# Will this change to a Trainium2 kernel pass its check?

The kernel runs 3 model parts in a row (gemma, jetmoe, whisper) on the 8 cores of one Trainium2 chip. It is written with Tile and Bass and kept as a source tree under src/, which a build step joins into one file. The check builds it, runs it in the instruction-level simulator with the race detector on, and compares the outputs with a reference. The source before the change passes.

## The change

~~~diff
--- a/src/common/plan.py
+++ b/src/common/plan.py
@@ -31,8 +31,10 @@
 }
 DENSE = {"w": (110592, 24576), "hid": (143232, 11264), "x": (188416, 19712)}
 WHISPER = {
-    "remote": (0, 32768),
-    "first": (32768, 57344),
+    "remote": (24576, 32768),
+    "first": (57344, 16384),
+    "second": (0, 24576),
+    "third": (73728, 16384),
     "memT": (90112, 15360),
     "late": (106496, 28672),
     "early": (135168, 8064),
@@ -46,7 +48,7 @@
     "gain": (2, 3), "y": (2, 3), "row_y": 1, "row_x": 1, "sum_y": 0, "sum_x": 6, "x1T": 0, "r2": 6,
     "w_gate": (4, 2), "w_up": (5, 3),
     "w_gate_piped": (0, 2, 4), "w_up_piped": (1, 3, 5),
-    "y2": (6, 5), "row_z": (0, 0, 0, 1), "sum_z": (7, 2, 7, 0),
+    "part": (6, 1, 5), "y2": (2, 2, 2, 7), "row_z": 0, "sum_z": (7, 7, 7, 0),
 }
 DOWN_BANKS = ((0, 3), (3, 3), (6, 3), (9, 3), (12, 2), (14, 2))
 CUT_BANKS = ({"vector": 0, "scalar": 1}, {"vector": 2, "scalar": 3}, {"vector": 4}, {"scalar": 5})
@@ -64,10 +66,11 @@
 }
 KV_BANKS = [2, 3, 4]
 KV_BANKS_BESIDE_SCORES = [6, 7]
-check_apart([JETMOE[r] for r in ("ws", "early", "late")], [GEMMA[r] for r in ("hid0", "h2", "wo")])
-check_apart([WHISPER[r] for r in ("first", "memT", "early")], [JETMOE[r] for r in ("recv", "ws", "keep")])
+FIRST = ("first", "second", "third")
+check_apart([JETMOE[r] for r in ("ws", "early", "late")], [GEMMA[r] for r in ("hid0", "h2", "hid3", "wo")])
+check_apart([WHISPER[r] for r in (*FIRST, "memT", "early")], [JETMOE[r] for r in ("recv", "ws", "keep")])
 check_apart([JETMOE[r] for r in ("mine0", "mine2")], [*DENSE.values(), *(WHISPER[r] for r in WHISPER)])
-check_apart([WHISPER[r] for r in ("remote", "first", "memT", "early")], DENSE.values())
+check_apart([WHISPER[r] for r in ("remote", *FIRST, "memT", "early")], DENSE.values())
 check_apart([JETMOE["x"], JETMOE["next"]], [*DENSE.values(), *(WHISPER[r] for r in WHISPER if r != "x")])
 assert GEMMA_Y == JETMOE["x"] and JETMOE["next"] == WHISPER["x"]
 
--- a/src/gemma/config.py
+++ b/src/gemma/config.py
@@ -8,6 +8,7 @@
 FF = 9216
 FC = FF // N_CORES
 NG = 3
+NF = 9
 EPS = 1e-6
 ROOT_D = 1.0 / 48.0
 CAP = 50.0
@@ -15,7 +16,8 @@
 BIG = 3.0e38
 def input_shard_spec():
     return {
-        **cut("w_q w_k w_v w_o w_gate w_up w_down", None, EIGHT),
+        **cut("w_q w_k w_v w_o w_gate w_up", None, EIGHT),
+        **cut("w_down", EIGHT, None),
         **cut("g_a2 g_m g_m2", EIGHT),
     }
 
--- a/src/gemma/loads.py
+++ b/src/gemma/loads.py
@@ -1,7 +1,7 @@
 import concourse.bass as bass
 from src.common.base import N_CORES, P
 from src.common.stream import in_steps, row, runs, tiles_of, whole
-from src.gemma.config import COLS, KD, NT
+from src.gemma.config import COLS, D, KD, NT
 from src.gemma.plan import gate_up_columns
 def rest(k, which):
     w, pieces = k.w_rest[which], []
@@ -43,13 +43,11 @@
         loads.append(main_rows(k, name, w, slice(384 * g, 384 * (g + 1)), 8))
     k.stream.load(f"ld_gu{g}", loads, after=after)
 def load_down(k, places):
-    rows = k.ins["w_down"].rearrange("(n i p) c -> n p i c", p=P, i=2)
-    loads = []
+    rows, loads = tiles_of(k.ins["w_down"]), []
     for region, count in places:
         for _ in range(count):
-            n = len(k.w_down) // 2
-            w = k.tile(region, f"w_down{n}", [P, 2, COLS])
-            k.w_down += [w[:, 0, :], w[:, 1, :]]
-            loads.append(whole(w, rows[n]))
+            n = len(k.w_down)
+            k.w_down.append(k.tile(region, f"w_down{n}", [P, D]))
+            loads.append(whole(k.w_down[n], rows[:, n, :]))
     k.stream.load(f"ld_down{len(k.w_down)}", loads)
 
--- a/src/gemma/mlp.py
+++ b/src/gemma/mlp.py
@@ -1,6 +1,7 @@
 from src.common.base import ACTF, ALU, N_CORES, P, SP, ts
-from src.common.matmul import accumulate, accumulate_in_parts
-from src.gemma.config import COLS, D, KD, NG
+from src.common.evacuate import copy
+from src.common.matmul import accumulate
+from src.gemma.config import COLS, D, KD, NF
 from src.gemma.norm import add_residual, scale, weigh
 def operands(k, name, g, t, j):
     f = P * (3 * g + j)
@@ -19,12 +20,11 @@
     nc.vector.tensor_tensor(out=gate[:], in0=ps["w_gate"][:], in1=r2, op=ALU.mult)
     nc.scalar.activation(out=gelu[:], in_=gate[:], func=ACTF.Gelu_apprx_tanh)
     nc.vector.tensor_tensor(out=up[:], in0=ps["w_up"][:], in1=r2, op=ALU.mult)
-    h = k.hid_mine[n % len(k.hid_mine)]
-    nc.vector.tensor_tensor(out=h[:], in0=gelu[:], in1=up[:], op=ALU.mult)
+    nc.vector.tensor_tensor(out=k.hid[t, g][:], in0=gelu[:], in1=up[:], op=ALU.mult)
 def gate_up_pipeline(k, g, t, n):
     nc, names = k.nc, ("w_gate", "w_up")
     ps = {name: k.bank(name + "_piped", [P, 3, P], turn=n) for name in names}
-    gate, gelu, up, h = k.gate, k.gelu[n % 2], k.up[n % 2], k.hid_mine[n % len(k.hid_mine)]
+    gate, gelu, up, h = k.gate, k.gelu[n % 2], k.up[n % 2], k.hid[t, g]
     pe, dve, act = range(3)
     read = [*(k.w_all[name, g] for name in names), *k.w_rest.values(), k.h_main[t], k.h_rest[t]]
     r2 = k.r2[:, t : t + 1, :].to_broadcast([P, 3, P])
@@ -44,16 +44,24 @@
         s.wait(nc.vector, activated, s.mark(scaled_up, dve, [ps["w_up"], k.r2]))
         hidden = nc.vector.tensor_tensor(out=h[:], in0=gelu[:], in1=up[:], op=ALU.mult)
         s.mark(hidden, dve, [gelu, up, h])
-def send_hidden(k, g, t, n):
-    k.ex_hid.gather(k.hid[t, g][:], k.hid_mine[n % len(k.hid_mine)][:])
-ORDER = [(g, r, j) for g in range(NG) for r in range(N_CORES) for j in range(3)]
-LAST_GROUP = (NG - 1) * N_CORES * 3
-SHARE_BEHIND, FINISH_BEHIND = 8, 60
-CUTS = ((LAST_GROUP,), (LAST_GROUP, LAST_GROUP + SHARE_BEHIND), (SHARE_BEHIND,), (SHARE_BEHIND, FINISH_BEHIND))
+FINISH_BEHIND, SUM_BEHIND, SHARE_BEHIND = 3, 5, 6
 def down(k, t):
+    part = k.y_part[t % 2]
+    if t > 1:
+        k.ex_out.release(part)
+    for owner in range(N_CORES):
+        if owner in (FINISH_BEHIND, SUM_BEHIND, SHARE_BEHIND):
+            yield
+        ps = k.bank("part", [P, COLS], turn=N_CORES * t + owner)
+        cols = ts(owner, COLS)
+        last = accumulate(k.nc, ps[:], [(k.hid[t, n // 3][:, n % 3, :], k.w_down[n][:, cols]) for n in range(NF)])
+        if t == 0 and owner == 0:
+            k.hidden_used = last
+        copy(k.nc, ("vector", "scalar")[owner % 2], part[:, owner, :], ps[:])
+    k.ex_out.scatter(k.y_parts[t][:], part[:], "R p S c -> S p R c")
+def total(k, t):
     y = k.bank("y2", [P, COLS], turn=t)
-    pairs = [(k.hid[t, g][:, r, j, :], k.w_down[9 * r + 3 * g + j]) for g, r, j in ORDER]
-    yield from accumulate_in_parts(k.nc, y[:], pairs, CUTS[t])
+    accumulate(k.nc, y[:], [(k.const.ident[:], k.y_parts[t][:, r, :]) for r in range(N_CORES)])
     weigh(k, t, "z", y[:], k.g_m2[:], k.zg[t][:])
 def finish(k, t):
     add_residual(k, t, "z", k.y_mine[t][:], k.zg[t][:], k.x1[:, t, :])
@@ -61,7 +69,7 @@
 def send_residual(k, t):
     k.ex_out.gather(k.y_all[t][:], k.x1[:, t, :])
 def send_unscaled(k, t):
-    k.ex_out.gather(k.zg_all[:], k.zg[t][:])
+    k.ex_last.gather(k.zg_all[:], k.zg[t][:])
 def finish_here(k, t, first):
     y, zg = (tile[:].rearrange("p r c -> p (r c)") for tile in (k.y_all[t], k.zg_all))
     r = scale(k, t, "z")
--- a/src/gemma/order.py
+++ b/src/gemma/order.py
@@ -10,7 +10,7 @@
 from src.gemma.config import COLS, D, KD, NG, NT
 from src.gemma.loads import load_attention, load_columns, load_down, load_first_group, load_gate_up
 from src.gemma.mlp import (
-    down, finish, finish_here, gate_up, gate_up_pipeline, send_hidden, send_residual, send_unscaled, store,
+    down, finish, finish_here, gate_up, gate_up_pipeline, send_residual, send_unscaled, store, total,
 )
 from src.gemma.norm import make_gain, make_row_gain, share
 from src.gemma.oproj import mlp_input, mlp_scale, output_projection, residual
@@ -99,8 +99,8 @@
     residual(k, 2)
     share(k, 1, "x")
 def first_group(k):
-    k.free("hid0", "hid1", "hid2", "hid3")
-    k.hid = {(t, g): k.tile(f"hid{t}", f"hid{t}{g}", [P, N_CORES, 3, P]) for t in range(NT) for g in range(NG)}
+    k.free("hid3")
+    k.hid = {(t, g): k.tile("hid3", f"hid{t}{g}", [P, 3, P]) for t in range(NT) for g in range(NG)}
     s = [mlp_scale(k, t) for t in range(NT)]
     u = [gate_up(k, 0, t, t) for t in range(NT)]
     run(u[0], 1)
@@ -113,66 +113,65 @@
     mlp_input(k, 3)
     play((u[1], 1), s[0], u[0], (u[1], 1), (s[1], 1), (u[1], 1), s[1], u[1], (u[2], 3), (s[2], 1))
     k.ex.settle()
-    k.ex_hid = Exchange(k.net, [tile[:] for tile in k.hid.values()], sends=12, lanes=5, stream="hid")
     load_gate_up(k, 2, None)
     k.free("wo")
-    load_down(k, [("wo", 8)])
-    send_hidden(k, 0, 0, 0)
-    send_hidden(k, 0, 1, 1)
-    play((u[3], 1), s[2], u[2])
-    send_hidden(k, 0, 2, 2)
-    play((u[3], 1), (s[3], 1), (u[3], 1), s[3], u[3])
-    send_hidden(k, 0, 3, 3)
+    load_down(k, [("wo", 2)])
+    play((u[3], 1), s[2], u[2], (u[3], 1), (s[3], 1), (u[3], 1), s[3], u[3])
     k.free("w0")
-    load_down(k, [("w0", 21)])
+    load_down(k, [("w0", 5), ("hid3", 2)])
 def other_groups(k):
     for n in range(NT, NG * NT):
         g, t = divmod(n, NT)
-        if n >= len(k.hid_mine):
-            k.ex_hid.release(k.hid_mine[n % len(k.hid_mine)])
         gate_up_pipeline(k, g, t, n)
-        send_hidden(k, g, t, n)
         if n == 7:
-            k.free("w1")
-            load_down(k, [("w1", 7)])
             yield
 def output(k, first):
-    k.free("w2", "wr")
+    k.free("h2", "hid0", "w1", "w2", "wr")
     k.y_mine = [k.tile("w2", f"y_mine{t}", [P, COLS]) for t in range(NT - 1)]
     k.row["z"] = k.tile("w2", "row_z", [P, P], F32)
     k.y_all = [k.tile("w2", f"y{t}", [P, N_CORES, COLS], at=GEMMA_Y[0] - GEMMA["w2"][0] + t * 2 * D) for t in range(NT)]
-    k.zg = [k.tile("wr", f"zg{t}", [P, COLS], F32) for t in range(NT - 1)] + [k.tile("wr", "zg3", [P, COLS])]
-    k.zg_all = k.tile("wr", "zg_all", [P, N_CORES, COLS])
-    k.rows["z"] = k.tile("wr", "rows_z", [P, P], F32)
-    k.ex_out = Exchange(k.net, [tile[:] for tile in (*k.y_all, k.rows["z"], k.zg_all)], sends=9, lanes=9, stream="out")
+    places = (("w1", None), ("wr", None), ("hid0", None), ("h2", 8192))
+    k.y_parts = [k.tile(r, f"y_parts{t}", [P, N_CORES, COLS], at=at) for t, (r, at) in enumerate(places)]
+    k.y_part = [k.tile(r, f"y_part{n}", [P, N_CORES, COLS], at=at) for n, (r, at) in enumerate((("h2", 12800), ("wr", None)))]
+    k.zg = [k.tile("w1", f"zg{t}", [P, COLS], F32) for t in range(NT - 1)] + [k.tile("h2", "zg3", [P, COLS], at=17408)]
+    k.rows["z"] = k.tile("hid0", "rows_z", [P, P], F32)
+    written = [tile[:] for tile in (*k.y_parts, *k.y_all, k.rows["z"])]
+    k.ex_out = Exchange(k.net, written, sends=12, lanes=9, stream="out")
     products = [down(k, t) for t in range(NT)]
-    k.hidden_sent = next(products[0])
-    run(products[1], 1)
+    run(products[0])
     yield
-    run(products[0])
     for t in (1, 2, 3):
+        run(products[t], 1)
+        if t > 1:
+            finish(k, t - 2)
+        run(products[t], 1)
+        total(k, t - 1)
         run(products[t], 1)
         share(k, t - 1, "z")
         if t == 1:
-            k.ex_hid.settle()
             k.ex.settle()
         if t == 2:
             send_residual(k, 3)
         if t == 3:
-            finish(k, 0)
-            finish(k, 1)
             k.ex_out.release(k.x1)
+            k.free("wr")
+            k.zg_all = k.tile("wr", "zg_all", [P, N_CORES, COLS])
+            k.ex_last = Exchange(k.net, [k.zg_all[:]], sends=1, lanes=1, stream="last")
         yield
-        if t == 3:
-            run(products[t], 1)
-            finish(k, 2)
         run(products[t])
     yield
+    finish(k, 2)
+    yield
+    total(k, 3)
     share(k, 3, "z")
     send_unscaled(k, 3)
     yield
-    yield from finish_here(k, 3, first)
+    columns = finish_here(k, 3, first)
+    run(columns, 1)
     k.ex_out.settle()
+    k.ex_last.settle()
+    yield
+    run(columns)
 def handed(k):
     return Handed([tile[:].rearrange("p r c -> p (r c)") for tile in k.y_all])
 
--- a/src/gemma/plan.py
+++ b/src/gemma/plan.py
@@ -19,7 +19,6 @@
     lay("keep", F32, sx=[P, NT], sx_eps=[P, NT], ra=[P, NT], r2=[P, NT, P], diag=[P, P], gate=[P, 3, P])
     lay("keep", F32, st=(2, [P, 8]), shares=(NT, [P, 8]), r=(NT, [P, 8]))
     lay("keep", x1T=(NT, [P, 2, P]), x1rT=(NT, [16, 2, P]), gelu=(2, [P, 3, P]), up=(2, [P, 3, P]))
-    lay("keep", hid_mine=(5, [P, 3, P]))
     k.row = {n: k.tile("keep", f"row_{n}", [P, P], F32) for n in "yx"}
     k.rows = {n: k.tile("keep", f"rows_{n}", [P, P], F32) for n in "yx"}
     k.w_rest = {name: k.tile("wr", f"{name}_rest", [P, 2, FC]) for name in ("w_gate", "w_up")}
--- a/src/jetmoe/config.py
+++ b/src/jetmoe/config.py
@@ -34,8 +34,8 @@
     + [(16, 3, 12, 4), (19, 2, 12, 4), (21, 1, 12, 4)]
 )
 SPENT_FROM = len(DOWN) - RING
-RING_PARTS = (0, 2, 6, RING, 2 * N_PIECES + len(DOWN))
-BESIDE = dict(dmas=4, flight=6)
+RING_AT = (3, 4, 5, 6, 7, 8, 0, 1, 2, 9, 10)
+RING_PARTS = (0, 6, 7, RING, 2 * N_PIECES + len(DOWN))
 COMPLETE = (9, 11, 14, 14)
 SEND_BEHIND = COMPLETE[1]
 FSJ = FSL // 16
--- a/src/jetmoe/loads.py
+++ b/src/jetmoe/loads.py
@@ -1,16 +1,16 @@
 import concourse.bass as bass
 from src.common.base import P, ts
 from src.common.stream import in_steps, runs, tiles_of, whole
-from src.jetmoe.config import BESIDE, DOWN, E, FSJ, N_PIECES, ND, OWN, PIECE, RING, RING_PARTS, TB
+from src.jetmoe.config import DOWN, E, FSJ, N_PIECES, ND, OWN, PIECE, RING_PARTS, TB
 def load_shared(k):
     slices = [in_steps(k.ws[:, n], runs(k.ins[name], ND), 4)[1] for n, name in enumerate(("w_sg", "w_su"))]
-    k.stream.load("shared", [([k.ws], slices[0] + slices[1])], flight=BESIDE["flight"])
+    k.stream.load("shared", [([k.ws], slices[0] + slices[1])])
 def load_shared_down(k):
     k.stream.load("shared_down", [whole(k.wsd, runs(k.ins["w_sd"], FSJ))])
 def load_routed(k, part, after=None):
     pieces = weight_pieces(k.ins)
     lo, hi = RING_PARTS[part], RING_PARTS[part + 1]
-    k.stream.load(f"routed{part}", [(k.ring, pieces[lo:hi])], after=after, **(BESIDE if hi < RING else {}))
+    k.stream.load(f"routed{part}", [(k.ring, pieces[lo:hi])], after=after)
 def load_small(k):
     nc, ins = k.nc, k.ins
     k.space.lay(k, "early", gT16=[P, ND], gates_own=[OWN, E])
--- a/src/jetmoe/order.py
+++ b/src/jetmoe/order.py
@@ -29,9 +29,10 @@
     place_tiles(k)
     load_small(k)
     load_shared(k)
+    load_routed(k, 0)
     make_constants(k)
 def prefetch(k, after):
-    load_routed(k, 0, after)
+    load_routed(k, 1, after)
     k.nc.scalar.preload_act_table(ACTF.Silu)
     make_zeros(k, "late")
 def receive(k, handed):
@@ -59,13 +60,14 @@
     between()
     transpose_half(k, b, 1, "scalar")
     gather_tile(k, b)
-def last_tiles(k):
+def third_tile(k):
     sum_squares(k, 0)
     gather_tile(k, 2)
     transpose_half(k, 2, 0, "vector")
     transpose_half(k, 2, 1, "scalar")
     sum_squares(k, 1)
     norm_scales(k, 0)
+def last_tile(k):
     gather_tile(k, 3)
     for b in (2, 3):
         sum_squares(k, b)
--- a/src/jetmoe/plan.py
+++ b/src/jetmoe/plan.py
@@ -3,7 +3,7 @@
 from src.common.sections import Signals
 from src.common.stream import Ring
 from src.jetmoe.config import (
-    batch_width, BATCHES, CAP, D, DSL, E, FSJ, FSL, N_BANKS, N_GROUPS, ND, NEXT_D, NF, OWN, PIECE, RING, STRIDE, T,
+    batch_width, BATCHES, CAP, D, DSL, E, FSJ, FSL, N_BANKS, N_GROUPS, ND, NEXT_D, NF, OWN, PIECE, RING_AT, STRIDE, T,
     TB,
 )
 MINE1 = 16384
@@ -24,7 +24,7 @@
     lay("keep", hs=(2, [P, FSL]), s_send=[P, TB, DSL], wsd=[P, FSJ, DSL])
     k.junk = k.tile("keep", "junk", [P, D], at=KEEP_JUNK)
     lay("early", gates=[P, TB, E])
-    k.ring = Ring(k.tc, [k.tile("ring", f"ring{i}", [P, PIECE]) for i in range(RING)])
+    k.ring = Ring(k.tc, [k.tile("ring", f"ring{i}", [P, PIECE], at=2 * PIECE * at) for i, at in enumerate(RING_AT)])
     lay("hs_all", hs_all=[P, FSJ, T])
     lay("next", x_next=[P, NEXT_D])
     k.y_recv = [k.tile("recv", f"y_recv{i}", [P, 2, batch_width(i)]) for i in batches]
--- a/src/schedule.py
+++ b/src/schedule.py
@@ -23,20 +23,20 @@
     run(mlp)
     jetmoe.route(j, 0)
     run(tail, 1)
-    jetmoe.prefetch(j, after=g.hidden_sent)
+    jetmoe.prefetch(j, after=g.hidden_used)
     jetmoe.receive(j, gemma.handed(g))
     for t in range(3):
         run(tail, 1)
-        if t == 0:
-            jetmoe.load_routed(j, 1)
-        else:
+        if t > 0:
             jetmoe.route(j, t)
     run(tail, 1)
     jetmoe.tile_ahead(j, 0, between=lambda: run(tail, 1))
     jetmoe.tile_ahead(j, 1)
     run(tail, 1)
+    jetmoe.third_tile(j)
+    run(tail, 1)
     jetmoe.load_routed(j, 2, after=g.last_sum)
-    jetmoe.last_tiles(j)
+    jetmoe.last_tile(j)
     run(tail)
     jetmoe.connect(j)
     for t in range(4):
--- a/src/whisper/loads.py
+++ b/src/whisper/loads.py
@@ -3,7 +3,8 @@
 from src.whisper.config import CW, D, IN_FLIGHT, LAST, LATE_IN_FLIGHT, NC, NF, NK, NM, UP
 def vectors(k):
     k.space.lay(k, "first", rowsA=[2, D], b_qkv=[1, 3, CW], b_ck=[1, 320])
-    k.space.lay(k, "first", rowsB=[4, D], rowsO=[3, CW], b_cv=[1, 320], b_cq=[1, CW], b_up=[1, UP])
+    k.space.lay(k, "first", rowsO=[3, CW], b_cv=[1, 320], b_cq=[1, CW], b_up=[1, UP])
+    k.space.lay(k, "second", rowsB=[4, D])
     def rows(tile, names):
         return [tile], [(tile[n : n + 1], row(k.ins[s][:])) for n, s in enumerate(names.split())]
     qkv = [k.b_qkv], [(k.b_qkv[:, n], row(k.ins["b_" + s][:])) for n, s in enumerate("qkv")]
@@ -15,10 +16,10 @@
     heads, own = (2, [P, 5, 320]), [P, NK, CW]
     first, rest = vectors(k)
     k.mem = [k.tile("first", "mem0", [P, D])]
-    k.space.lay(k, "first", w_ck=heads, w_qkv=(3, own))
-    k.mem += [k.tile("first", f"mem{f}", [P, D]) for f in range(1, NF)]
-    k.space.lay(k, "first", w_cv=heads, w_cq=own)
-    k.space.lay(k, "first", w_oO=[P, NC, CW], w_oC=[P, 2, CW])
+    k.space.lay(k, "first", w_ck=heads)
+    k.space.lay(k, "second", w_qkv=(3, own), w_oO=[P, NC, CW], w_oC=[P, 2, CW])
+    k.mem += [k.tile("second" if f < 4 else "third", f"mem{f}", [P, D]) for f in range(1, NF)]
+    k.space.lay(k, "third", w_cv=heads, w_cq=own)
     memr = tiles_of(ins["mem"])
     wck, wcv = runs(ins["w_ck"], NK), runs(ins["w_cv"], NK)
     wo = ins["w_o"][:, :].rearrange("(i r) c -> r i c", r=320)
--- a/src/whisper/order.py
+++ b/src/whisper/order.py
@@ -38,7 +38,7 @@
     rows_sent = yield
     load_frames(k, rows_sent)
     k.nc.scalar.preload_act_table_set("natural_log_exp_and_others")
-    make_zeros(k, "first")
+    make_zeros(k, "second")
     keep_warm(k, 9, 7)
     core_registers(k)
     constants(k)
--- a/src/whisper/vectors.py
+++ b/src/whisper/vectors.py
@@ -13,7 +13,7 @@
     nc.vector.memset(k.second[:, 1:2], 1.0)
     k.eps = k.tile("first", "eps", [P, 1], F32)
     nc.vector.memset(k.eps[:], EPS)
-    k.space.lay(k, "first", QA=[P, 120], QB=[P, 120], QC=[P, 120])
+    k.space.lay(k, "third", QA=[P, 120], QB=[P, 120], QC=[P, 120])
     for t in (k.QA, k.QB, k.QC):
         nc.vector.memset(t[:], 0.0)
 def more_constants(k):
@@ -29,7 +29,8 @@
     k.mark["cleared"] = k.nc.gpsimd.memset(k.OUT[:], 0.0)
 def row_tables(k):
     pool = k.nc.gpsimd
-    k.space.lay(k, "first", sel=[120, 2, 128], tok=[120, 2, T], tokC=[120, TC])
+    k.space.lay(k, "third", sel=[120, 2, 128], tok=[120, 2, T])
+    k.tokC = k.tile("first", "tokC", [120, TC])
     pool.memset(k.sel[:], 1.0)
     pool.memset(k.tok[:], 0.0)
     pool.memset(k.tokC[:], 0.0)
~~~

## Review

The change moves and splits regions of whisper, moves tiles of gemma and ring slots of jetmoe, replaces the hidden gather by a scatter of partial products, and reorders loads. What do the region tables, the bank table and the disjointness checks of src/common/plan.py look like before the change?

~~~text
$ cat -n src/common/plan.py | sed -n '1,80p'
1	from src.common.arena import check_apart
2	CONST = (210688, 2304)
3	GEMMA = {
4	    "h2": (0, 18432),
5	    "hid0": (18432, 18432),
6	    "hid1": (36864, 18432),
7	    "hid2": (55296, 18432),
8	    "hid3": (73728, 18432),
9	    "wo": (92160, 9216),
10	    "wr": (101376, 9216),
11	    "w0": (110592, 24576),
12	    "w1": (135168, 24576),
13	    "w2": (159744, 24576),
14	    "keep": (184320, 26368),
15	}
16	GEMMA_Y = (162176, 18432)
17	JETMOE = {
18	    "ring": (0, 90112),
19	    "hs_all": (90112, 11264),
20	    "mine2": (105472, 1024),
21	    "mine0": (159744, 1536),
22	    "xT": (110592, 16384),
23	    "recv": (126976, 8192),
24	    "rows": (135168, 8064),
25	    "ws": (143232, 11264),
26	    "early": (154496, 5248),
27	    "x": (162176, 18432),
28	    "late": (180608, 3712),
29	    "keep": (184320, 23808),
30	    "next": (208128, 2560),
31	}
32	DENSE = {"w": (110592, 24576), "hid": (143232, 11264), "x": (188416, 19712)}
33	WHISPER = {
34	    "remote": (0, 32768),
35	    "first": (32768, 57344),
36	    "memT": (90112, 15360),
37	    "late": (106496, 28672),
38	    "early": (135168, 8064),
39	    "wide": (143232, 15744),
40	    "work": (180608, 27520),
41	    "x": (208128, 2560),
42	}
43	GEMMA_BANKS = {
44	    "xT": (0, 1, 6), "rot": 7, "k": 2, "v": 3, "q": (4, 5),
45	    "scores": 6, "turned": 1, "mix": 7,
46	    "gain": (2, 3), "y": (2, 3), "row_y": 1, "row_x": 1, "sum_y": 0, "sum_x": 6, "x1T": 0, "r2": 6,
47	    "w_gate": (4, 2), "w_up": (5, 3),
48	    "w_gate_piped": (0, 2, 4), "w_up_piped": (1, 3, 5),
49	    "y2": (6, 5), "row_z": (0, 0, 0, 1), "sum_z": (7, 2, 7, 0),
50	}
51	DOWN_BANKS = ((0, 3), (3, 3), (6, 3), (9, 3), (12, 2), (14, 2))
52	CUT_BANKS = ({"vector": 0, "scalar": 1}, {"vector": 2, "scalar": 3}, {"vector": 4}, {"scalar": 5})
53	TURN_BANKS = ((6, 7), (6, 7), (0, 1), (4, 5))
54	SUM_BANKS = ({"vector": 2, "scalar": 3}, {"vector": 6, "scalar": 7}, {"vector": 6}, {"scalar": 7})
55	WHISPER_BANKS = {
56	    "b_qkv": 2, "columns": 5,
57	    "x_own": 3, "hT": (7, 5), "qk": 6, "v": 7, "qk_turned": 5, "qkc_turned": 7,
58	    "self_scores": (6, 5, 7), "self_P": 6, "self_mix": 5,
59	    "project": (5, 6), "gram": 7,
60	    "memT": (0, 1),
61	    "cq_rows": 0, "cq_gb": 5, "cq": 7, "cq_turned": 7, "cqc": 5,
62	    "scores": (0, 3), "P": (0, 1, 3, 4), "norm": 0, "mix": 2, "mix_c": 5,
63	    "up_gb": 4, "x2_turned": 7, "up": (0, 1, 2, 3, 4), "ln3": 6, "down": (7, 5, 0), "reduce": 4,
64	}
65	KV_BANKS = [2, 3, 4]
66	KV_BANKS_BESIDE_SCORES = [6, 7]
67	check_apart([JETMOE[r] for r in ("ws", "early", "late")], [GEMMA[r] for r in ("hid0", "h2", "wo")])
68	check_apart([WHISPER[r] for r in ("first", "memT", "early")], [JETMOE[r] for r in ("recv", "ws", "keep")])
69	check_apart([JETMOE[r] for r in ("mine0", "mine2")], [*DENSE.values(), *(WHISPER[r] for r in WHISPER)])
70	check_apart([WHISPER[r] for r in ("remote", "first", "memT", "early")], DENSE.values())
71	check_apart([JETMOE["x"], JETMOE["next"]], [*DENSE.values(), *(WHISPER[r] for r in WHISPER if r != "x")])
72	assert GEMMA_Y == JETMOE["x"] and JETMOE["next"] == WHISPER["x"]
~~~

The tables show ring at 0 to 90112 of JETMOE over h2 and hid0 to hid3 of GEMMA, and wr, w1 and w2 higher up. In which order does the first half of src/gemma/order.py issue its steps before the change?

~~~text
$ cat -n src/gemma/order.py | sed -n '1,80p'
1	from src.common.arena import Space
2	from src.common.base import F32, N_CORES, P
3	from src.common.exchange import Exchange
4	from src.common.handover import Handed
5	from src.common.matmul import keep_warm, make_zeros
6	from src.common.plan import GEMMA, GEMMA_BANKS, GEMMA_Y
7	from src.common.program import Layer
8	from src.common.steps import play, run
9	from src.gemma.attention import attend, make_mask
10	from src.gemma.config import COLS, D, KD, NG, NT
11	from src.gemma.loads import load_attention, load_columns, load_down, load_first_group, load_gate_up
12	from src.gemma.mlp import (
13	    down, finish, finish_here, gate_up, gate_up_pipeline, send_hidden, send_residual, send_unscaled, store,
14	)
15	from src.gemma.norm import make_gain, make_row_gain, share
16	from src.gemma.oproj import mlp_input, mlp_scale, output_projection, residual
17	from src.gemma.plan import place_tiles
18	from src.gemma.qkv import (
19	    input_scale, input_stats, load_tables, project_k, project_q, project_v, rotary_tables, rotate_k, transpose_x,
20	)
21	class Gemma(Layer):
22	    def __init__(self, program):
23	        super().__init__(program, "gemma", Space(program.arena, "gemma", GEMMA, GEMMA_BANKS))
24	        self.w_all, self.w_main, self.w_down = {}, {}, []
25	def prologue(k):
26	    place_tiles(k)
27	    early = [*k.k_raw, *k.v, *k.mixT, *k.rows.values(), *k.h_main, *k.h_rest]
28	    k.ex = Exchange(k.net, [tile[:] for tile in early], sends=24, lanes=6, stream="early")
29	    load_attention(k)
30	    load_first_group(k, "w_gate", None)
31	    k.const.make_ones()
32	    load_tables(k)
33	    load_columns(k)
34	    make_zeros(k, "w2")
35	    keep_warm(k, 9, 7)
36	    k.const.make_identity()
37	    make_mask(k)
38	    k.program.rank("gpsimd")
39	    k.ga = make_gain(k, "ga", k.ga_raw[:], [P, KD])
40	    k.const.make_identity32()
41	    transpose_x(k, 0, range(3), "vector")
42	    input_stats(k, 0)
43	    keep_warm(k, 4, 4)
44	    transpose_x(k, 1, (0, 1), "vector")
45	    transpose_x(k, 1, (2,), "scalar")
46	    input_stats(k, 1)
47	    input_scale(k, 0)
48	    project_k(k, 0)
49	    rot = [rotary_tables(k, u) for u in range(2)]
50	    run(rot[0], 1)
51	    keep_warm(k, 7, 4)
52	    project_v(k, 0)
53	    transpose_x(k, 2, (0, 1), "vector")
54	    transpose_x(k, 2, (2,), "scalar")
55	    run(rot[0])
56	    transpose_x(k, 3, (0, 1), "vector")
57	    transpose_x(k, 3, (2,), "scalar")
58	    input_stats(k, 2)
59	    input_stats(k, 3)
60	    rotate_k(k, 0)
61	    project_k(k, 1)
62	    input_scale(k, 1)
63	    project_v(k, 1)
64	    run(rot[1], 1)
65	    return rot[1]
66	def attention(k):
67	    attention_output(k, attend_tiles(k, prologue(k)))
68	def attend_tiles(k, rot1):
69	    q, a = ([stage(k, t) for t in range(NT)] for stage in (project_q, attend))
70	    play(q[0], rot1, (q[1], 1), (a[0], 1), q[1], (a[0], 1), (q[2], 1), (a[1], 1), a[0])
71	    rotate_k(k, 1)
72	    play(q[2], (a[1], 1), (q[3], 2), a[1], (a[2], 1), q[3], lambda: keep_warm(k, 4, 4), (a[2], 1), (a[3], 1), a[2])
73	    k.g_a2, k.g_m2 = make_row_gain(k, "g_a2", 0), make_row_gain(k, "g_m2", 1)
74	    k.gm = make_gain(k, "gm", k.gm_raw[:], [P, 2])
75	    k.gr = make_gain(k, "gr", k.gr_raw[:], [16, 2])
76	    keep_warm(k, 4, 4)
77	    return a[3]
78	def attention_output(k, last):
79	    o = [output_projection(k, t) for t in range(NT)]
80	    play((last, 1), (o[0], 1), last, o[0], (o[1], 1))
~~~

What does the second half of src/gemma/order.py free, lay and yield before the change, so that the new order can be set against it?

~~~text
$ cat -n src/gemma/order.py | sed -n '80,159p'
80	    play((last, 1), (o[0], 1), last, o[0], (o[1], 1))
81	    share(k, 0, "y")
82	    load_first_group(k, "w_up", k.last_row)
83	    play(o[1], (o[2], 1))
84	    share(k, 1, "y")
85	    run(o[2])
86	    keep_warm(k, 5, 5)
87	    residual(k, 0)
88	    run(o[3], 1)
89	    share(k, 2, "y")
90	    mlp_input(k, 0)
91	    run(o[3])
92	    residual(k, 1)
93	    share(k, 3, "y")
94	    keep_warm(k, 6, 5)
95	    share(k, 0, "x")
96	    mlp_input(k, 1)
97	    load_gate_up(k, 1, k.last_x1T)
98	    keep_warm(k, 4, 5)
99	    residual(k, 2)
100	    share(k, 1, "x")
101	def first_group(k):
102	    k.free("hid0", "hid1", "hid2", "hid3")
103	    k.hid = {(t, g): k.tile(f"hid{t}", f"hid{t}{g}", [P, N_CORES, 3, P]) for t in range(NT) for g in range(NG)}
104	    s = [mlp_scale(k, t) for t in range(NT)]
105	    u = [gate_up(k, 0, t, t) for t in range(NT)]
106	    run(u[0], 1)
107	    share(k, 2, "x")
108	    mlp_input(k, 2)
109	    run(u[0], 1)
110	    residual(k, 3)
111	    play((u[0], 1), (s[0], 1))
112	    share(k, 3, "x")
113	    mlp_input(k, 3)
114	    play((u[1], 1), s[0], u[0], (u[1], 1), (s[1], 1), (u[1], 1), s[1], u[1], (u[2], 3), (s[2], 1))
115	    k.ex.settle()
116	    k.ex_hid = Exchange(k.net, [tile[:] for tile in k.hid.values()], sends=12, lanes=5, stream="hid")
117	    load_gate_up(k, 2, None)
118	    k.free("wo")
119	    load_down(k, [("wo", 8)])
120	    send_hidden(k, 0, 0, 0)
121	    send_hidden(k, 0, 1, 1)
122	    play((u[3], 1), s[2], u[2])
123	    send_hidden(k, 0, 2, 2)
124	    play((u[3], 1), (s[3], 1), (u[3], 1), s[3], u[3])
125	    send_hidden(k, 0, 3, 3)
126	    k.free("w0")
127	    load_down(k, [("w0", 21)])
128	def other_groups(k):
129	    for n in range(NT, NG * NT):
130	        g, t = divmod(n, NT)
131	        if n >= len(k.hid_mine):
132	            k.ex_hid.release(k.hid_mine[n % len(k.hid_mine)])
133	        gate_up_pipeline(k, g, t, n)
134	        send_hidden(k, g, t, n)
135	        if n == 7:
136	            k.free("w1")
137	            load_down(k, [("w1", 7)])
138	            yield
139	def output(k, first):
140	    k.free("w2", "wr")
141	    k.y_mine = [k.tile("w2", f"y_mine{t}", [P, COLS]) for t in range(NT - 1)]
142	    k.row["z"] = k.tile("w2", "row_z", [P, P], F32)
143	    k.y_all = [k.tile("w2", f"y{t}", [P, N_CORES, COLS], at=GEMMA_Y[0] - GEMMA["w2"][0] + t * 2 * D) for t in range(NT)]
144	    k.zg = [k.tile("wr", f"zg{t}", [P, COLS], F32) for t in range(NT - 1)] + [k.tile("wr", "zg3", [P, COLS])]
145	    k.zg_all = k.tile("wr", "zg_all", [P, N_CORES, COLS])
146	    k.rows["z"] = k.tile("wr", "rows_z", [P, P], F32)
147	    k.ex_out = Exchange(k.net, [tile[:] for tile in (*k.y_all, k.rows["z"], k.zg_all)], sends=9, lanes=9, stream="out")
148	    products = [down(k, t) for t in range(NT)]
149	    k.hidden_sent = next(products[0])
150	    run(products[1], 1)
151	    yield
152	    run(products[0])
153	    for t in (1, 2, 3):
154	        run(products[t], 1)
155	        share(k, t - 1, "z")
156	        if t == 1:
157	            k.ex_hid.settle()
158	            k.ex.settle()
159	        if t == 2:
~~~

Which tiles does src/gemma/plan.py lay in h2, hid0, wr, w0, w1, w2 and keep, and how large are they?

~~~text
$ cat -n src/gemma/plan.py | sed -n '1,60p'
1	from functools import partial
2	from src.common.base import F32, N_CORES, P, ts
3	from src.gemma.config import COLS, D, FC, HD, KD, NT, T
4	def place_tiles(k):
5	    lay = partial(k.space.lay, k)
6	    lay("hid0", x=(NT, [P, D]))
7	    lay("hid1", xT=(2, [P, KD, 256]))
8	    lay("hid2", wq=[P, KD, HD], wk=[P, KD, P], wv=[P, KD, P])
9	    lay("hid3", mixT=(NT, [P, N_CORES, 2, P]))
10	    lay("wo", wo=[P, 16, COLS])
11	    lay("h2", h_main=(NT, [P, 16, P]), h_rest=(NT, [P, 2, P]))
12	    lay("w1", rot_raw=[P, 2, NT, P], g2_raw=[1, 2, COLS], cs=[P, 3, T], rot=[P, 2, NT, P])
13	    lay("w1", k_raw=(2, [P, 2, 256]), kT=(2, [P, 2, 256]), v=(2, [P, 2, 2, P]))
14	    lay("w1", tmp_k=(2, [P, 2, 256]), tmp_q=(2, [P, 2, P]), q_raw=(2, [P, 2, P]))
15	    lay("w2", k_mine=(2, [P, 256]), v_mine=(2, [P, 2, P]), qT=(NT, [P, 2, P]), mix=(NT, [P, 2, P]))
16	    lay("w2", F32, tanh=(2, [P, 384]), yg=(NT, [P, COLS]))
17	    lay("w2", p=(2, [P, 384]), pT=(2, [P, 384]), junk_x=[P, D])
18	    lay("keep", ga_raw=[P, KD], xs=[P, NT, COLS], gm_raw=[P, 2], gr_raw=[16, 2], junk=[P, COLS], x1=[P, NT, COLS])
19	    lay("keep", F32, sx=[P, NT], sx_eps=[P, NT], ra=[P, NT], r2=[P, NT, P], diag=[P, P], gate=[P, 3, P])
20	    lay("keep", F32, st=(2, [P, 8]), shares=(NT, [P, 8]), r=(NT, [P, 8]))
21	    lay("keep", x1T=(NT, [P, 2, P]), x1rT=(NT, [16, 2, P]), gelu=(2, [P, 3, P]), up=(2, [P, 3, P]))
22	    lay("keep", hid_mine=(5, [P, 3, P]))
23	    k.row = {n: k.tile("keep", f"row_{n}", [P, P], F32) for n in "yx"}
24	    k.rows = {n: k.tile("keep", f"rows_{n}", [P, P], F32) for n in "yx"}
25	    k.w_rest = {name: k.tile("wr", f"{name}_rest", [P, 2, FC]) for name in ("w_gate", "w_up")}
26	    for name in ("w_gate", "w_up"):
27	        gate_up_columns(k, name, 0)
28	def gate_up_columns(k, name, g):
29	    w = k.w_all[name, g] = k.tile(f"w{g}", f"{name}{g}", [P, 16, 384])
30	    k.w_main[name, g] = [w[:, :, ts(j, P)] for j in range(3)]
31	    return w
~~~

How does src/common/arena.py place a tile with at, free a region, and check for overlap or for a full region?

~~~text
$ cat -n src/common/arena.py | sed -n '1,80p'
1	from src.common.base import BF16, BYTES, F32, product
2	SBUF_BYTES = 212992
3	N_BANKS = 8
4	BANK_BYTES = 2048
5	def rounded(n, to=32):
6	    return (n + to - 1) // to * to
7	def overlap(a, b):
8	    return a[0] < b[0] + b[1] and b[0] < a[0] + a[1]
9	def check_apart(one, other):
10	    shared = [(a, b) for a in one for b in other if overlap(a, b)]
11	    assert not shared, shared
12	class Arena:
13	    def __init__(self, sbuf, psum):
14	        self.sbuf, self.psum, self.count = sbuf, psum, 0
15	    def place(self, name, shape, dtype, at):
16	        size = product(shape[1:]) * BYTES[dtype]
17	        assert 0 <= at and at + size <= SBUF_BYTES and at % 32 == 0, (name, at, size)
18	        return self.sbuf.tile(list(shape), dtype, name=name, offset=at)
19	    def bank(self, name, shape, dtype, bank):
20	        size = product(shape[1:]) * BYTES[dtype]
21	        assert bank * BANK_BYTES + size <= N_BANKS * BANK_BYTES, (name, bank, size)
22	        self.count += 1
23	        return self.psum.tile(list(shape), dtype, name=f"{name}_{self.count}", offset=bank * BANK_BYTES)
24	class Space:
25	    def __init__(self, arena, layer, regions, banks):
26	        self.arena, self.layer, self.regions, self.banks = arena, layer, regions, banks
27	        ranges = sorted(regions.values())
28	        for n, one in enumerate(ranges):
29	            check_apart([one], ranges[n + 1 :])
30	        assert sum(ranges[-1]) <= SBUF_BYTES, (layer, ranges[-1])
31	        self.used = dict.fromkeys(regions, 0)
32	    def tile(self, region, name, shape, dtype=BF16, at=None):
33	        first, size = self.regions[region]
34	        need = rounded(product(shape[1:]) * BYTES[dtype])
35	        if at is None:
36	            at = self.used[region]
37	            self.used[region] += need
38	        assert at + need <= size, (self.layer, region, name, at, need, size)
39	        return self.arena.place(f"{self.layer}_{name}", shape, dtype, first + at)
40	    def lay(self, owner, region, dtype=BF16, **shapes):
41	        for name, shape in shapes.items():
42	            if isinstance(shape, tuple):
43	                tiles = [self.tile(region, f"{name}{i}", shape[1], dtype) for i in range(shape[0])]
44	            else:
45	                tiles = self.tile(region, name, shape, dtype)
46	            setattr(owner, name, tiles)
47	    def free(self, *regions):
48	        for region in regions:
49	            self.used[region] = 0
50	    def bank(self, role, shape, dtype=F32, turn=0):
51	        banks = role if isinstance(role, int) else self.banks[role]
52	        if not isinstance(banks, int):
53	            banks = banks[turn % len(banks)]
54	        return self.arena.bank(f"{self.layer}_{role}", shape, dtype, banks)
~~~

The arena does not check a tile against the other tiles of its region, so tiles with at inside one region may share bytes; Exchange is built in src/gemma/order.py with sends and lanes. What do sends and lanes decide in src/common/exchange.py?

~~~text
$ cat -n src/common/exchange.py | sed -n '1,80p'
1	import concourse.bass as bass
2	from concourse.kernels.custom_comms import collective
3	from src.common.base import ALL, ALU
4	from src.common.peers import Peers
5	RING = 51
6	EVERY_ENGINE = 16
7	class Net:
8	    def __init__(self, tc):
9	        self.tc, self.nc, self.peers, self.opened = tc, tc.nc, Peers(tc), 0
10	    def block(self, buffers, slots, stream):
11	        n = slots if self.opened else RING
12	        self.opened += 1
13	        return self.tc.collective(replica_groups=ALL, shared_outs=list(buffers), sems=n, stream=stream)
14	class Exchange:
15	    def __init__(self, net, buffers, sends, lanes, stream=None, tally=False):
16	        self.tc, self.nc, self.peers = net.tc, net.nc, net.peers
17	        self.block = net.block(buffers, sends + lanes, stream)
18	        self.cc = self.block.__enter__()
19	        slots = list(self.cc.sems)[-(sends + lanes) :]
20	        self.arrivals, self.lanes, self.tally = slots[:sends], slots[sends:], tally
21	        self.unread = []
22	        self.to_root = []
23	        self.at_root = []
24	    def _lane(self, wanted=True):
25	        if not wanted:
26	            return None
27	        lane = self.lanes.pop(0)
28	        self.lanes.append(lane)
29	        while not self.tally and any(u[0] is lane for u in self.unread):
30	            self._settle_oldest()
31	        return lane
32	    def _close(self):
33	        if self.block is not None:
34	            self.block.__exit__(None, None, None)
35	            self.block = None
36	    def _sent(self, lane, count, sources):
37	        self._close()
38	        if lane is not None:
39	            self.unread.append((lane, count, sources))
40	    @property
41	    def last_send(self):
42	        return self.cc.last_trigger
43	    def everyone(self, dst, src, announce=True, lane=True, **pattern):
44	        arrived, lane = self.arrivals.pop(0), self._lane(lane)
45	        how = {} if lane is None else {"local_sem": lane}
46	        inc = self.cc.remote_dma_broadcast_einops(dst, src, remote_sem=arrived, **how, **pattern)
47	        self._sent(lane, self.nc.gpsimd.remote_dma_broadcast_local_sem_inc, [src])
48	        if announce:
49	            self.announce((arrived, inc, [dst]))
50	        return arrived, inc, [dst]
51	    def scatter(self, dst, src, pattern, **how):
52	        return self.everyone(dst, src, rearrange=pattern, **how)
53	    def gather(self, dst, src):
54	        free = " ".join("abcd"[: len(src.shape) - 1])
55	        return self.everyone(dst, src, repeat=f"R p {free} -> S p R {free}")
56	    def announce(self, arrival):
57	        sem, inc, buffers = arrival
58	        self.cc.wait_inc(sem, inc, acquire=buffers)
59	    def _transfer(self, to, mask, pieces, arrived):
60	        pieces = [([src], [bass.Dst(dst, rid=to.rid, pnc=to.pnc, write_sem=arrived.sem)]) for dst, src in pieces]
61	        return bass.RemoteDMATransfer(dma_engine_mask=mask, pieces=pieces, alu_op=bass.HOSTGEN_ALU_COPY)
62	    def pair(self, moves):
63	        arrived, lane = self.arrivals.pop(0), self._lane()
64	        share = EVERY_ENGINE // len(moves(0))
65	        for arm, rank in self.peers.arms():
66	            transfers = []
67	            for n, (flip, pieces) in enumerate(moves(rank % 2)):
68	                to, mask = self.peers.reach(arm, rank ^ flip)
69	                mine = sum(1 << e for e in range(n * share, (n + 1) * share))
70	                assert mask & mine == mine, (arm.logical, mask)
71	                transfers.append(self._transfer(to, mine, pieces, arrived))
72	            self.cc.remote_dma_fused(transfers, local_sem=lane)
73	        every = [piece for parity in range(2) for _, pieces in moves(parity) for piece in pieces]
74	        self._sent(lane, EVERY_ENGINE, [src for _, src in every])
75	        self.announce((arrived, EVERY_ENGINE, [dst for dst, _ in every]))
76	    def root(self, pieces, buffers, lane=True, own=False, wait=True):
77	        arrived, lane = self.arrivals.pop(0), self._lane(lane)
78	        if lane is not None:
79	            self.to_root.append((lane, [src for _, src in pieces(0)]))
80	        for arm, rank in self.peers.arms():
~~~

The change alters the yields of the gemma output and the calls that src/schedule.py makes between them. What is the whole order of calls in src/schedule.py before the change?

~~~text
$ cat -n src/schedule.py | sed -n '1,75p'
1	from src.common.steps import run
2	from src.gemma import order as gemma
3	from src.jetmoe import order as jetmoe
4	from src.whisper import order as whisper
5	def run_layers(program):
6	    with program.tc.manual_schedule():
7	        g, j, w = gemma.Gemma(program), jetmoe.Jetmoe(program), whisper.Whisper(program)
8	        gemma.attention(g)
9	        gemma.first_group(g)
10	        gemma_to_jetmoe(g, j)
11	        jetmoe.before_routed(j)
12	        jetmoe.routed(j)
13	        jetmoe_to_whisper(j, w)
14	        whisper.self_attention(w)
15	        whisper.self_output(w)
16	        whisper.cross_attention(w)
17	        whisper.cross_mixing(w)
18	        whisper.cross_output(w, stores=lambda: jetmoe.collected(j))
19	def gemma_to_jetmoe(g, j):
20	    mlp, tail = gemma.other_groups(g), gemma.output(g, first=jetmoe.D)
21	    run(mlp, 1)
22	    jetmoe.begin(j)
23	    run(mlp)
24	    jetmoe.route(j, 0)
25	    run(tail, 1)
26	    jetmoe.prefetch(j, after=g.hidden_sent)
27	    jetmoe.receive(j, gemma.handed(g))
28	    for t in range(3):
29	        run(tail, 1)
30	        if t == 0:
31	            jetmoe.load_routed(j, 1)
32	        else:
33	            jetmoe.route(j, t)
34	    run(tail, 1)
35	    jetmoe.tile_ahead(j, 0, between=lambda: run(tail, 1))
36	    jetmoe.tile_ahead(j, 1)
37	    run(tail, 1)
38	    jetmoe.load_routed(j, 2, after=g.last_sum)
39	    jetmoe.last_tiles(j)
40	    run(tail)
41	    jetmoe.connect(j)
42	    for t in range(4):
43	        gemma.store(g, t)
44	    jetmoe.load_shared_down(j)
45	    jetmoe.load_routed(j, 3)
46	def jetmoe_to_whisper(j, w):
47	    head, tail = whisper.prepare(w), jetmoe.combine(j)
48	    run(head, 1)
49	    run(tail, 1)
50	    head.send(j.rows_sent)
51	    run(tail)
52	    run(head)
53	    jetmoe.fallback(j)
54	    whisper.connect(w, jetmoe.handed(j))
55	    jetmoe.open_root(j)
56	    w.drips += jetmoe.collections(j)
~~~

The release and settle code of src/common/exchange.py was not in the first 80 lines. What do release and settle wait for?

~~~text
$ cat -n src/common/exchange.py | sed -n '80,150p'
80	        for arm, rank in self.peers.arms():
81	            to, mask = self.peers.reach(arm, 0)
82	            if rank or own:
83	                how = {} if lane is None else {"local_sem": lane}
84	                self.cc.remote_dma_fused([self._transfer(to, mask, pieces(rank), arrived)], **how)
85	            if not rank and wait:
86	                self._wait_at_root(arrived, own, mask, buffers)
87	        self._close()
88	        if not wait:
89	            self.at_root.append((arrived, own))
90	    def _wait_at_root(self, arrived, own, mask, buffers):
91	        increments = self.peers.root_increments + own * mask.bit_count()
92	        self.cc.wait_inc(arrived, increments, acquire=list(buffers))
93	    def root_arrived(self, buffers):
94	        for arm, rank in self.peers.arms():
95	            mask = self.peers.reach(arm, 0)[1]
96	            sent = [s for s, (_, own) in zip(self.to_root, self.at_root) if rank or own]
97	            for lane in {id(lane): lane for lane, _ in sent}.values():
98	                sources = [sources for other, sources in sent if other is lane]
99	                count = len(sources) * mask.bit_count()
100	                self.cc.wait_inc(lane, count, acquire_for_writing=sum(sources, []), block_collective=True)
101	            for arrived, own in () if rank else self.at_root:
102	                self._wait_at_root(arrived, own, mask, buffers)
103	        self.at_root, self.to_root = [], []
104	    def _settle_oldest(self):
105	        lane, count, sources = self.unread.pop(0)
106	        self.cc.wait_inc(lane, count, acquire_for_writing=sources, block_collective=True)
107	    def release(self, tile):
108	        while any(src.tensor.name == tile[:].tensor.name for u in self.unread for src in u[2]):
109	            self._settle_oldest()
110	    def settle(self):
111	        if self.tally and self.unread:
112	            sources = [src for u in self.unread for src in u[2]]
113	            self.unread = [(self.unread[0][0], sum(u[1] for u in self.unread), sources)]
114	        while self.unread:
115	            self._settle_oldest()
116	def sum_over_cores(tc, part, total):
117	    collective(tc, "AllReduce", ALU.add, ALL, ins=[part], outs=[total])
118	def gather_over_cores(tc, part, every):
119	    collective(tc, "AllGather", ALU.bypass, ALL, ins=[part], outs=[every])
~~~

The change depends on jetmoe order: third_tile, last_tile, begin and receive. What do route, receive, tile_ahead, last_tiles and connect call and touch?

~~~text
$ cat -n src/jetmoe/order.py | sed -n '22,100p'
22	from src.jetmoe.route import make_constants, pick_mine, route_counts, route_positions, routing_products
23	from src.jetmoe.routed import gate_section, up_section, up_start_section
24	from src.jetmoe.shared import shared_activate, shared_gather_send, shared_products, shared_rows_exchange, shared_turn
25	class Jetmoe(Layer):
26	    def __init__(self, program):
27	        super().__init__(program, "jetmoe", Space(program.arena, "jetmoe", JETMOE, {}))
28	def begin(k):
29	    place_tiles(k)
30	    load_small(k)
31	    load_shared(k)
32	    make_constants(k)
33	def prefetch(k, after):
34	    load_routed(k, 0, after)
35	    k.nc.scalar.preload_act_table(ACTF.Silu)
36	    make_zeros(k, "late")
37	def receive(k, handed):
38	    k.x = handed.columns(D)
39	def route(k, step):
40	    if step == 0:
41	        route_counts(k)
42	        owned_mask(k)
43	        owner_totals(k)
44	        overflow_limits(k)
45	    elif step == 1:
46	        routing_products(k)
47	        route_positions(k)
48	        window_starts(k)
49	        overflow_counts(k)
50	        owned_positions(k)
51	        pick_mine(k)
52	        weigh_rows(k)
53	    else:
54	        overflow_flag(k)
55	        weigh_turn(k)
56	        load_slots_in_use(k)
57	def tile_ahead(k, b, between=lambda: None):
58	    transpose_half(k, b, 0, "vector")
59	    between()
60	    transpose_half(k, b, 1, "scalar")
61	    gather_tile(k, b)
62	def last_tiles(k):
63	    sum_squares(k, 0)
64	    gather_tile(k, 2)
65	    transpose_half(k, 2, 0, "vector")
66	    transpose_half(k, 2, 1, "scalar")
67	    sum_squares(k, 1)
68	    norm_scales(k, 0)
69	    gather_tile(k, 3)
70	    for b in (2, 3):
71	        sum_squares(k, b)
72	    for h in range(2):
73	        transpose_half(k, 3, h, "vector")
74	    norm_scales(k, 1)
75	def connect(k):
76	    remote = [k.hs_all[:], k.sx[0:OWN, :], k.x_next[:], *(tile[:] for tile in k.y_recv)]
77	    k.ex = Exchange(k.net, remote, sends=3 + len(BATCHES) + 2, lanes=len(BATCHES) + 1)
78	def before_routed(k):
79	    shared_products(k, 0)
80	    hs = [shared_activate(k, 0)]
81	    shared_products(k, 1)
82	    slot_scales_prepare(k)
83	    slot_scales(k)
84	    hs.append(shared_activate(k, 1))
85	    evacuate_gathered(k, (ND - 1,))
86	    shared_products(k, 2)
87	    shared_turn(k, 0, hs[0])
88	    evacuate_gathered(k, range(0, 4))
89	    shared_turn(k, 1, hs[1])
90	    hs.append(shared_activate(k, 2))
91	    evacuate_gathered(k, range(4, BLOCKS_BEFORE))
92	    shared_products(k, 3)
93	    shared_turn(k, 2, hs[2])
94	def routed(k):
95	    p = k.pipe
96	    keep_own_rows(k)
97	    gate_section(k, p)
98	    sent = shared_gather_send(k)
99	    load_window_starts(k)
100	    up_start_section(k, p)
~~~

On the lines read, the offsets of y_parts, y_part, zg and rows_z inside w1, wr, hid0 and h2 stay clear of each other in time order of the frees. The JETMOE region rows shares 135168 to 143232 with the new y_parts0 and the zg tiles in w1. Which jetmoe tiles does src/jetmoe/plan.py place, and where?

~~~text
$ cat -n src/jetmoe/plan.py | sed -n '1,60p'
1	from functools import partial
2	from src.common.base import F32, N_CORES, P
3	from src.common.sections import Signals
4	from src.common.stream import Ring
5	from src.jetmoe.config import (
6	    batch_width, BATCHES, CAP, D, DSL, E, FSJ, FSL, N_BANKS, N_GROUPS, ND, NEXT_D, NF, OWN, PIECE, RING, STRIDE, T,
7	    TB,
8	)
9	MINE1 = 16384
10	KEEP_JUNK = 16384
11	def place_tiles(k):
12	    lay, batches = partial(k.space.lay, k), range(len(BATCHES))
13	    lay("xT", xT=[P, ND, T])
14	    lay("ws", ws=[P, 2, ND, FSL])
15	    k.free("xT", "ws")
16	    lay("x", F32, sg=[P, NF, CAP])
17	    k.free("x")
18	    lay("x", y=[P, TB, D])
19	    lay("xT", hid=[P, NF, CAP], yw=[P, ND, 2, N_CORES, 16])
20	    k.y_send = [k.tile("ws", f"y_send{i}", [P, 2, batch_width(i)]) for i in batches]
21	    lay("rows", hT=[P, ND, CAP], hsT=[P, 2, T], hs_last=[P, FSL])
22	    lay("keep", sx=[P, D])
23	    lay("keep", F32, sg_s=[P, FSL], sg_last=[P, FSL])
24	    lay("keep", hs=(2, [P, FSL]), s_send=[P, TB, DSL], wsd=[P, FSJ, DSL])
25	    k.junk = k.tile("keep", "junk", [P, D], at=KEEP_JUNK)
26	    lay("early", gates=[P, TB, E])
27	    k.ring = Ring(k.tc, [k.tile("ring", f"ring{i}", [P, PIECE]) for i in range(RING)])
28	    lay("hs_all", hs_all=[P, FSJ, T])
29	    lay("next", x_next=[P, NEXT_D])
30	    k.y_recv = [k.tile("recv", f"y_recv{i}", [P, 2, batch_width(i)]) for i in batches]
31	    k.mine = [
32	        k.tile(region, f"mine{i}", [OWN, batch_width(i)], at=at)
33	        for i, (region, at) in enumerate((("mine0", 0), ("x", MINE1), ("mine2", 0)))
34	    ]
35	    k.ps = [k.bank(i, [P, 512]) for i in range(N_BANKS)]
36	    k.pipe, k.sums = Pipeline(k), {}
37	def block_place(bank, slot):
38	    return bank[:, slot * STRIDE : slot * STRIDE + CAP]
39	def bank_view(bank, n, at=0, width=CAP):
40	    return bank[:, 0 : n * STRIDE].rearrange("p (a s) -> p a s", s=STRIDE)[:, :, at : at + width]
41	class Pipeline(Signals):
42	    def __init__(self, k):
43	        super().__init__()
44	        alloc = k.tc.alloc_semaphore
45	        for name in ("blocks", "gated", "upped", "filled", "taken"):
46	            setattr(self, name, alloc(name))
47	        for name in ("full", "cut", "turned"):
48	            setattr(self, name, [alloc(f"{name}{g}") for g in range(N_GROUPS)])
49	        steps = k.sections.listed("step", 5 + N_GROUPS)
50	        self.started, self.tile3, self.summed, self.sent, self.spent, *self.rows = steps
~~~

src/jetmoe/plan.py holds eight PSUM banks as k.ps; the new gemma tail takes banks 0, 1, 2, 5, 6 and 7 in GEMMA_BANKS between jetmoe steps. Where do gather_tile, transpose_half, sum_squares and norm_scales sit, and which banks do they name?

~~~text
$ grep -rnE 'def (gather_tile|transpose_half|sum_squares|norm_scales|evacuate_gathered|weigh_turn|load_slots_in_use|overflow_flag)|\.ps\[|GATHER|RING_PARTS|BESIDE' src/jetmoe
src/jetmoe/dispatch.py:6:def sum_squares(k, b):
src/jetmoe/dispatch.py:10:def norm_scales(k, u):
src/jetmoe/dispatch.py:18:def transpose_half(k, b, h, engine):
src/jetmoe/dispatch.py:26:    bank = k.ps[1 + j // PER_BANK]
src/jetmoe/dispatch.py:29:def gather_tile(k, b):
src/jetmoe/dispatch.py:45:    nc, out = k.nc, k.ps[6][:, 2 * STRIDE : 2 * STRIDE + CAP]
src/jetmoe/dispatch.py:49:def evacuate_gathered(k, js, signal=None):
src/jetmoe/down.py:15:        k.nc, block_place(k.ps[b], slot), w, k.hid[:, fb, :], k.shape_reg, whole=fb == 0,
src/jetmoe/down.py:47:        src = bank_view(k.ps[b], n)[:, :, bass.ds(k.start_of[c], WIN)].rearrange("p a (u r) -> p a u r", u=2)
src/jetmoe/down.py:58:        tb = k.ps[b][:].bitcast(BF16)
src/jetmoe/down.py:67:    src, dst = k.ps[TURN_BANKS[g][u]][:].bitcast(BF16)[:, 0 : n * P], k.y_send[i][:, u, at : at + n * P]
src/jetmoe/owners.py:35:def load_slots_in_use(k):
src/jetmoe/owners.py:65:def weigh_turn(k):
src/jetmoe/config.py:37:RING_PARTS = (0, 2, 6, RING, 2 * N_PIECES + len(DOWN))
src/jetmoe/config.py:38:BESIDE = dict(dmas=4, flight=6)
src/jetmoe/fallback.py:27:def overflow_flag(k):
src/jetmoe/fallback.py:63:        turned = s.ps[j % 2][:].bitcast(BF16)[:, 0:P]
src/jetmoe/fallback.py:74:                ps = s.ps[2 + 2 * m + i][:, 0:P]
src/jetmoe/fallback.py:88:        ps = s.ps[6][:]
src/jetmoe/fallback.py:108:        ps = s.ps[c][0:OWN, :]
src/jetmoe/shared.py:6:    return k.ps[(0, N_BANKS - 1)[b % 2]]
src/jetmoe/shared.py:29:    return k.ps[6][:].bitcast(BF16)[:, 2 * (STRIDE + 2) : 2 * (STRIDE + 2) + 2 * P]
src/jetmoe/shared.py:50:    return k.ps[N_BANKS - 1][:, 512 - DSL : 512]
src/jetmoe/routed.py:19:                k.nc, block_place(k.ps[b], slot), w, k.hT[:, j, :], k.shape_reg, whole=j == 0,
src/jetmoe/routed.py:56:        nc.scalar.activation(k.sg[:, PER_BANK * b : PER_BANK * b + n, :], bank_view(k.ps[b], n), ACTF.Silu).then_inc(
src/jetmoe/routed.py:65:        nc.vector.tensor_tensor(k.hid[:, sl, :], bank_view(k.ps[b], n), k.sg[:, sl, :], ALU.mult).then_inc(
src/jetmoe/loads.py:4:from src.jetmoe.config import BESIDE, DOWN, E, FSJ, N_PIECES, ND, OWN, PIECE, RING, RING_PARTS, TB
src/jetmoe/loads.py:7:    k.stream.load("shared", [([k.ws], slices[0] + slices[1])], flight=BESIDE["flight"])
src/jetmoe/loads.py:12:    lo, hi = RING_PARTS[part], RING_PARTS[part + 1]
src/jetmoe/loads.py:13:    k.stream.load(f"routed{part}", [(k.ring, pieces[lo:hi])], after=after, **(BESIDE if hi < RING else {}))
~~~

The grep pointed to src/jetmoe/dispatch.py for gather banks. Which banks does each step hold over the tail steps?

~~~text
$ cat -n src/jetmoe/dispatch.py | sed -n '1,60p'
1	from src.common.base import ALU, BF16, F32, P, ts
2	from src.common.evacuate import copy, scaled_blocks, split_in_two
3	from src.common.matmul import accumulate, multiply_used, turn
4	from src.common.norms import rsqrt_by_power, square_sum
5	from src.jetmoe.config import CAP, D, EPS, ND, PER_BANK, STRIDE, TB
6	def sum_squares(k, b):
7	    if b == 0:
8	        k.ssq = k.tile("early", "ssq", [P, TB], F32)
9	    square_sum(k.nc, k.junk[:], k.x[b][:], k.ssq[:, b : b + 1])
10	def norm_scales(k, u):
11	    if u == 0:
12	        k.mean_square, k.rstd = (k.tile("keep", n, [P, TB], F32) for n in ("mean_square", "rstd"))
13	    two = ts(u, TB // 2)
14	    k.nc.gpsimd.tensor_scalar(k.mean_square[:, two], k.ssq[:, two], 1.0 / D, EPS, ALU.mult, ALU.add)
15	    rsqrt_by_power(k.nc, k.rstd[:, two], k.mean_square[:, two], k.const)
16	def x_blocks(k, b):
17	    return k.x[b][:].rearrange("p (q j) -> p j q", j=ND)
18	def transpose_half(k, b, h, engine):
19	    js, place = ts(h, ND // 2), k.bank((0, 7)[h], [P, ND // 2, P], BF16)
20	    blocks = x_blocks(k, b)[:, js, :]
21	    k.last_turned = turn(
22	        k.nc, [place[:, j, :] for j in range(ND // 2)], [blocks[:, j, :] for j in range(ND // 2)], k.const.ident
23	    )
24	    scaled_blocks(k.nc, engine, k.xT[:, js, ts(b, P)], place[:], k.gT[:, js])
25	def gather_place(k, j):
26	    bank = k.ps[1 + j // PER_BANK]
27	    o = (j % PER_BANK) * STRIDE
28	    return bank[:, o : o + CAP]
29	def gather_tile(k, b):
30	    nc = k.nc
31	    for j in range(ND):
32	        multiply_used(
33	            nc, gather_place(k, j), x_blocks(k, b)[:, j, :], k.pick[:, b, :], k.shape_reg, whole=b == 0,
34	            start=b == 0 and j % PER_BANK == 0, stop=b == TB - 1,
35	        )
36	def slot_scales_prepare(k):
37	    nc = k.nc
38	    hi = k.tile("keep", "rs_hi", [P, TB])
39	    lo = k.tile("keep", "rs_lo", [P, TB])
40	    split_in_two(nc, hi[:], lo[:], k.rstd[:])
41	    k.rs_wide = k.tile("late", "rs_wide", [P, 2, TB, P])
42	    for n, part in enumerate((hi, lo)):
43	        nc.vector.tensor_copy(k.rs_wide[:, n], part[:].rearrange("p (b o) -> p b o", o=1).to_broadcast([P, TB, P]))
44	def slot_scales(k):
45	    nc, out = k.nc, k.ps[6][:, 2 * STRIDE : 2 * STRIDE + CAP]
46	    accumulate(nc, out, [(k.rs_wide[:, n // TB, n % TB, :], k.pick[:, n % TB, :]) for n in range(2 * TB)])
47	    k.slot_rstd = k.tile("keep", "slot_rstd", [P, CAP], F32)
48	    copy(nc, "vector", k.slot_rstd[:], out)
49	def evacuate_gathered(k, js, signal=None):
50	    nc = k.nc
51	    for j in js:
52	        done = nc.vector.scalar_tensor_tensor(
53	            k.hT[:, j, :], gather_place(k, j), k.gT[:, j : j + 1], k.slot_rstd[:], ALU.mult, ALU.mult
54	        )
55	        if signal is not None:
56	            done.then_inc(signal, 1)
~~~

Gather banks 1 to 6 are held from tile_ahead of tile 0 on, and the tail then uses banks 7 and 0, so they stay apart. Without hid_mine (5 tiles of 768 bytes), the tiles laid after it in GEMMA keep, g_m2 among them, move down by 3840, toward the jetmoe junk, which lies at 16384 to 20480 of keep. src/jetmoe/dispatch.py shows that sum_squares writes junk; other writers of junk or keep tiles may exist. The code that takes and frees the jetmoe ring slots was not read. Does the changed kernel pass?

## Verdict

1. The change keeps hidden tiles local, scatters w_down partial products and sums eight of them; jetmoe ring slots, loads and whisper regions move.
2. Memory: y_parts2 and rows_z end at 23552, below the first ring part at 24576. y_parts0 and the zg tiles in w1 end at 143232, where ws begins. In h2, y_parts3, y_part0 and zg3 do not meet. Slots over them load in routed2, after ex_out and ex_last settle (order.py).
3. PSUM: gather_tile holds banks 1 to 6 (dispatch.py 25 to 35); the tail then uses 7 and 0.
4. Counts: ex_out makes four scatters, four shares, three finishes and one residual, which is 12 sends. ex_out.release precedes reuse of y_part. With 30 slots of ex, 21 fill the ring of 51; ex_last opens after ex settles. Streams stay at the same number.
5. Weightiest risk: g_m2 moves down by 3840 in keep, toward the jetmoe junk ending at 20480; its exact place was not established. Its last use, total(3), comes before third_tile calls sum_squares, so order holds even if they meet. zg_all over y_parts1 comes after total(1).
6. Open: release of the ring slots toward whisper, unseen jetmoe keep tiles, and bf16 rounding of partial products. Each is likely harmless.

Forecast: passes.

## The check

~~~text
tile_stack_gemma_jetmoe_whisper.py: 50 modules, 3120 lines
Relative error of output 0 in the simulator: 7.949e-03
Relative error of output 1 in the simulator: 8.996e-03
Relative error of output 2 in the simulator: 1.013e-02
1 passed
~~~

## What the pass rests on

The run passed, with relative errors of at most 1.013e-02. The changed down writes each y_part tile a second time for t above 1, after ex_out.release. Before that guard is taken away: how does Tile treat a write to the source of a send that no wait has covered?

~~~text
$ grep -rnE 'acquire_for_writing|still (being )?(sent|read)|open send|unwaited' lib/concourse/tile.py
(library or docs, not printed)
~~~

Where exactly do the release, the copy into part and the scatter lie in src/gemma/mlp.py as it now stands?

~~~text
$ grep -rnE 'release|part\b|if t > 1' src/gemma/mlp.py
49:    part = k.y_part[t % 2]
50:    if t > 1:
51:        k.ex_out.release(part)
55:        ps = k.bank("part", [P, COLS], turn=N_CORES * t + owner)
60:        copy(k.nc, ("vector", "scalar")[owner % 2], part[:, owner, :], ps[:])
61:    k.ex_out.scatter(k.y_parts[t][:], part[:], "R p S c -> S p R c")
~~~

The guard stands at lines 50 and 51 of src/gemma/mlp.py, and the copy at line 60 writes part before the scatter at line 61. Is the reading of a send's source seen by Tile without a wait on its local semaphore?

~~~text
$ cat -n lib/concourse/tile.py | sed -n '600,668p'
(library or docs, not printed)
~~~

The docstring in lib/concourse/tile.py answers the question: with a local semaphore on the send, Tile tracks nothing of its completion, and an announced wait must hold later writers of the source. Lines 50 and 51 of src/gemma/mlp.py call it before y_part is reused. Does the race detector report these writes without it?

k.ex_out.release(part) in down orders the second use of each y_part tile behind the local completion of the scatter that still reads it. Each of the two tiles serves two token tiles, t and t + 2. Tile does not track the completion of a send with its own lane, and the later settle comes after the rewrite. Without the release, the first vector and scalar copies of t = 2 write y_part0 with nothing ordering them behind the DMA reads of the scatter of t = 0, which should be a data race.

~~~diff
--- a/src/gemma/mlp.py
+++ b/src/gemma/mlp.py
@@ -47,8 +47,6 @@
 FINISH_BEHIND, SUM_BEHIND, SHARE_BEHIND = 3, 5, 6
 def down(k, t):
     part = k.y_part[t % 2]
-    if t > 1:
-        k.ex_out.release(part)
     for owner in range(N_CORES):
         if owner in (FINISH_BEHIND, SUM_BEHIND, SHARE_BEHIND):
             yield
~~~

The build likely succeeds and the simulator stops with a RaceCondition on gemma_y_part0: a copy from PSUM in down at t = 2 writes it against the DMA read of the first scatter.

~~~text
tile_stack_gemma_jetmoe_whisper.py: 50 modules, 3118 lines
E   concourse.bass_interp.WorkerRaceCondition: Worker process crashed during simulation: 1 (exit code 1), 2 (exit code 1), 3 (exit code 1), 4 (exit code 1), 5 (exit code 1), 6 (exit code 1), 7 (exit code 1), 8 (exit code 1)
E   Worker 1 raised bass_rust.RaceCondition: Single-core race (core 0)
E   WRITE(gemma_y_part0_3429) without proper synchronization with prior op READ(gemma_y_part0_3429) that updates collective_12_88 to 16, but this WRITE only waited on collective_12_88 >= 0. The prior op reads the source of core 0's remote-DMA group 26: 8 of 8 directions arrived; core 0 semaphore 101: arrival value 2, this WRITE is ordered after 16; core 5 semaphore 101: arrival value 4, this WRITE is ordered after 0; core 2 semaphore 101: arrival value 2, this WRITE is ordered after 0; core 7 semaphore 101: arrival value 2, this WRITE is ordered after 0; core 3 semaphore 101: arrival value 2, this WRITE is ordered after 0; core 4 semaphore 101: arrival value 2, this WRITE is ordered after 0; core 1 semaphore 101: arrival value 2, this WRITE is ordered after 0; core 6 semaphore 101: arrival value 2, this WRITE is ordered after 0 (semaphore values counted in increments since the start of the program).
E   Prior Instruction I-3527 :  PL RemoteDMABroadcastHostgenTriggerAnt wait:S[monotonic_254]>=R[Pool_monotonic_254_cnt] out=[dt.bfloat16@gemma_y_parts0_3425_set:[[2304, 128], [1, 2304]]] in=[dt.bfloat16@gemma_y_part0_3429_set:[[2304, 128], [1, 2304]]] contiguous_bytes=576 remote_sem=101 remote_sem_name=collective_0_88 local_sem_update=SyncUpdate(sync_type='semaphore', id=113, ant_name='collective_12_88', update_mode='sem-add-imm', update_value=16, update_reg=None) src_stride_d=576 src_stride_i=262144 src_stride_j=0 dst_stride_s=576 dst_stride_i=262144 dst_stride_j=0 dim_i=128 dim_j=1 dst_shared=False cce=0 cce_dtype=0 replica_group_size=8 port_peer_only=False  layer=timed_kernel
E   Current Instruction I-3653 : DVE TensorCopy wait:S[PE_88]>=1110 out=[dt.bfloat16@gemma_y_part0_3429_set:[[2304, 128], [1, 288]]] in=[dt.float32@gemma_part_123_3643_set:[[288, 128], [1, 288]]]  update:S[DVE_88]++1 layer=timed_kernel
E   Prior READ AP: PhysicalAccessPattern(ap=[[2304, 128], [1, 288]], offset=0, dtype=dt.bfloat16, dynamic_ap_info=None, memref='gemma_y_part0_3429', memsetref='gemma_y_part0_3429_set', shape_register=None, bass_ap=None)
E   Current WRITE AP: PhysicalAccessPattern(ap=[[2304, 128], [1, 288]], offset=0, dtype=dt.bfloat16, dynamic_ap_info=None, memref='gemma_y_part0_3429', memsetref='gemma_y_part0_3429_set', shape_register=None, bass_ap=None)
E   Shadow view of prior READ:1381
E   Shadow view of current WRITE:1381
E   Prior Instruction Traceback:
E     File "test_sim_stack_gemma_jetmoe_whisper.py", line 1161, in test_tile_stack_gemma_jetmoe_whisper
E       _rtest()
E     File "test_sim_stack_gemma_jetmoe_whisper.py", line 867, in test_tile_stack_gemma_jetmoe_whisper
E       _ret = tile_stack_gemma_jetmoe_whisper_kernel(tc, ins, outs)
E     File "src/main.py:11, in tile_stack_gemma_jetmoe_whisper_kernel
E       schedule__run_layers(common_program__Program(tc, ins, outs, list(SPECS), sbuf, psum))
E     File "src/schedule.py:10, in schedule__run_layers
E       schedule__gemma_to_jetmoe(g, j)
E     File "src/schedule.py:25, in schedule__gemma_to_jetmoe
E       common_steps__run(tail, 1)
E     File "src/common/steps.py:4, in common_steps__run
E       next(steps)
E     File "src/gemma/order.py:141, in gemma_order__output
E       common_steps__run(products[0])
E     File "src/common/steps.py:4, in common_steps__run
E       next(steps)
E     File "src/gemma/mlp.py:59, in gemma_mlp__down
E       k.ex_out.scatter(k.y_parts[t][:], part[:], "R p S c -> S p R c")
E     File "src/common/exchange.py:52, in scatter
E       return self.everyone(dst, src, rearrange=pattern, **how)
E     File "src/common/exchange.py:46, in everyone
E       inc = self.cc.remote_dma_broadcast_einops(dst, src, remote_sem=arrived, **how, **pattern)
E     File "concourse/tile.py", line 989, in remote_dma_broadcast_einops
E     File "concourse/bass.py", line 830, in remote_dma_broadcast_einops
E   Current Instruction Traceback:
E     File "test_sim_stack_gemma_jetmoe_whisper.py", line 1161, in test_tile_stack_gemma_jetmoe_whisper
E       _rtest()
E     File "test_sim_stack_gemma_jetmoe_whisper.py", line 867, in test_tile_stack_gemma_jetmoe_whisper
...
E     File "src/common/evacuate.py:4, in common_evacuate__copy
E       return nc.vector.tensor_copy(out, src)
E   caused by RuntimeError: in instruction I-3653: OpDebugInfo(OpDebugInfoData { op_name: None, tensorizer_id: None, filename: Some("tile_stack_gemma_jetmoe_whisper.py"), lineno: Some(584), bass_funcname: Some("common_evacuate__copy"), kernel_name: Some("test_tile_stack_gemma_jetmoe_whisper:timed_kernel"), 
E   (The other workers' errors are in this exception's `raised`, and on stderr.)
1 failed
~~~

## Why

In src/gemma/mlp.py, down fills y_part0 for t = 0 and again for t = 2, and each scatter takes a lane as its local semaphore. The release at lines 50 and 51 waits, through _settle_oldest in src/common/exchange.py, on the first scatter's lane before the second filling. With those lines removed, worker 1 raised RaceCondition: the vector TensorCopy wrote gemma_y_part0 having waited only on collective_12_88 >= 0, while the scatter's read brings it to 16. With them the check passed. The runs bear out this guard and do not isolate the ring slots, whisper regions, PSUM banks or shifted keep tiles. In these runs, refilling the source of a send with a local semaphore raced without a wait on that semaphore and held with one.

Read before the verdict: src/common/plan.py:1-80, src/gemma/order.py:1-80, src/gemma/order.py:80-159, src/gemma/plan.py:1-60, src/common/arena.py:1-80, src/common/exchange.py:1-80, src/schedule.py:1-75, src/common/exchange.py:80-150, src/jetmoe/order.py:22-100, src/jetmoe/plan.py:1-60, src/jetmoe/dispatch.py:1-60.
